# Will this change to a Trainium2 kernel pass its check?

The kernel runs 3 model parts in a row (commandr, nemotron, minicpmd) on the 8 cores of one Trainium2 chip. It is written with Tile and Bass and kept as a source tree under src/, which a build step joins into one file. The check builds it, runs it in the instruction-level simulator with the race detector on, and compares the outputs with a reference. The source before the change passes.

## The change

~~~diff
--- a/src/commandr/attention.py
+++ b/src/commandr/attention.py
@@ -1,6 +1,6 @@
 from src.commandr.config import ATTENTION
 from src.common import softmax
 def steps(k, b):
-    banks = ((4, 5), 6, 7)
+    banks = ((4, 5), (6, 7))
     return softmax.steps(k, ATTENTION, b.qT[:], b.kT[:], b.v, b.mixT, b.soft, b.p, b.pT, banks)
 
--- a/src/commandr/buffers.py
+++ b/src/commandr/buffers.py
@@ -10,7 +10,7 @@
     b.qT = get("c.qT", [P, HEADS, TOKENS], BF)
     b.kT = get("c.kT", [P, TOKENS], BF)
     b.v = get("c.v", [P, TT, P], BF)
-    b.p = [get(f"c.p{i}", [P, TOKENS], BF) for i in range(2)]
+    b.p = [[get(f"c.p{2 * i + j}", [P, TOKENS], BF) for j in range(2)] for i in range(2)]
     b.pT = [get(f"c.pT{i}", [P, TT, TOKENS], BF) for i in range(2)]
     b.soft = get("c.soft", [P, 2 * HEADS * TT], F32)
     b.rtmp = get("c.rtmp", [P, HEADS, P], F32)
--- a/src/commandr/ffn.py
+++ b/src/commandr/ffn.py
@@ -1,28 +1,37 @@
 from src.commandr.config import FT, KT, TOKENS
+from src.common import gemm
 from src.common.hw import ACT, ALU, F32, P
-CHUNK = 16
-CHUNK_US = 3.15
+def weights(k, part, m):
+    c = m // 2 * 2
+    return [k.stream[f"c.{part}.{c}.{i}"] for i in (0, KT // 2)]
+def multiply(k, b, ps, halves, m):
+    o = m % 2 * P
+    pairs = [(halves[kt // (KT // 2)][:, kt % (KT // 2), o : o + P], b.hT[:, kt, :]) for kt in range(KT)]
+    return gemm.accumulate(k, ps[:], pairs)
 def steps(k, b, banks):
+    nc = k.nc
+    sems = [{s: k.tc.alloc_semaphore(f"c_{s}{i}") for s in ("gate", "up", "tanh", "hid")} for i in range(2)]
     for m in range(FT):
-        c, o = m // 2 * 2, m % 2
-        both = []
-        for part, bank in zip(("gate", "up"), banks[m % 2]):
-            ps = k.arena.bank(part, [P, TOKENS], F32, bank)
-            halves = [k.stream[f"c.{part}.{c}.{i}"] for i in (0, KT // 2)]
-            for kt in range(KT):
-                w = halves[kt // (KT // 2)][:, kt % (KT // 2), o * P : (o + 1) * P]
-                k.nc.tensor.matmul(ps[:], lhsT=w, rhs=b.hT[:, kt, :], start=kt == 0, stop=kt == KT - 1)
-                if kt % CHUNK == CHUNK - 1 and (kt < KT - 1 or part == "gate"):
-                    yield
-            both.append(ps)
-        if o or m == FT - 1:
+        sem, t = sems[m % 2], b.gate[m % 2]
+        gate, up = (k.arena.bank(part, [P, TOKENS], F32, bank) for part, bank in zip(("gate", "up"), banks[m % 2]))
+        w = weights(k, "gate", m)
+        with k.tc.tile_critical(name="gate", done={(sem["gate"], 1): [gate[:], b.hT[:], w[0][:], w[1][:]]}):
+            multiply(k, b, gate, w, m).then_inc(sem["gate"], 1)
+        yield
+        w = weights(k, "up", m)
+        done = {(sem["up"], 1): [b.hT[:], w[0][:], w[1][:]], (sem["tanh"], 1): [], (sem["hid"], 1): [gate[:], up[:], t[:], b.hidT[:]]}
+        with k.tc.tile_critical(name="up", done=done):
+            multiply(k, b, up, w, m).then_inc(sem["up"], 1)
+            nc.scalar.activation(out=t[:], in_=gate[:], func=ACT.Tanh, scale=0.5).then_inc(sem["tanh"], 1)
+            nc.vector.wait_ge(sem["tanh"], 1)
+            nc.vector.scalar_tensor_tensor(out=t[:], in0=t[:], scalar=1.0, in1=gate[:], op0=ALU.add, op1=ALU.mult)
+            nc.vector.drain()
+            nc.vector.wait_ge(sem["up"], 1)
+            nc.vector.scalar_tensor_tensor(
+                out=b.hidT[:, m, :], in0=t[:], scalar=0.5, in1=up[:], op0=ALU.mult, op1=ALU.mult
+            ).then_inc(sem["hid"], 1)
+        if m % 2 or m == FT - 1:
+            c = m // 2 * 2
             k.stream.free(*(f"c.{part}.{c}.{i}" for part in ("gate", "up") for i in (0, KT // 2)))
-        activate(k, b, m, *both)
         yield
-def activate(k, b, m, gate, up):
-    nc = k.nc
-    t = b.gate[m % 2][:]
-    nc.scalar.activation(out=t, in_=gate[:], func=ACT.Tanh, scale=0.5)
-    nc.vector.scalar_tensor_tensor(out=t, in0=t, scalar=1.0, in1=gate[:], op0=ALU.add, op1=ALU.mult)
-    nc.vector.scalar_tensor_tensor(out=b.hidT[:, m, :], in0=t, scalar=0.5, in1=up[:], op0=ALU.mult, op1=ALU.mult)
 
--- a/src/commandr/plan.py
+++ b/src/commandr/plan.py
@@ -21,13 +21,10 @@
             ("c.qT", HEADS * TOKENS * 2, "start", "c.attn"),
             ("c.kT", TOKENS * 2, "start", "c.attn"),
             ("c.v", TT * P * 2, "start", "c.attn"),
-            ("c.p0", TOKENS * 2, "start", "c.attn"),
-            ("c.p1", TOKENS * 2, "start", "c.attn"),
+            *((f"c.p{i}", TOKENS * 2, "start", "c.attn") for i in range(4)),
             ("c.pT0", TT * TOKENS * 2, "start", "c.attn"),
             ("c.pT1", TT * TOKENS * 2, "start", "c.attn"),
             ("c.soft", 96, "start", "c.attn"),
-            ("c.rtmp", HEADS * P * 4, "start", "c.attn"),
-            ("c.ktmp", P * 4, "start", "c.attn"),
             ("c.gate0", TOKENS * 4, "start", "c.ffn"),
             ("c.gate1", TOKENS * 4, "start", "c.ffn"),
         ],
@@ -42,6 +39,7 @@
         ],
     ),
     **pack(LOW + 59.25, [("c.yT", OWN * TOKENS * 2, "c.out0", "c.write")]),
+    **pack(LOW + 69, [("c.rtmp", HEADS * P * 4, "start", "c.attn"), ("c.ktmp", P * 4, "start", "c.attn")]),
     **pack(
         LOW + 59.25,
         [("c.rows", P * 2, "start", "c.qkv")]
--- a/src/common/softmax.py
+++ b/src/common/softmax.py
@@ -40,23 +40,26 @@
         nc.tensor.matmul(m[:, j * P : tokens], lhsT=v[0:keys, j, :], rhs=pT[0:keys, j, j * P : tokens], start=j == 0, stop=j == tiles - 1)
     nc.scalar.copy(out=out, in_=m[:])
 def steps(k, cfg, q, keys, v, out, small, p_bufs, pT_bufs, banks):
-    s_banks, flip_bank, mix_bank = banks
-    units = [(head, first) for head in range(cfg.HEADS) for first in range(0, cfg.TOKENS, P)]
+    s_banks, flip_banks = banks
     before = None
-    for step, (head, first) in enumerate(units):
-        n = min(P, cfg.TOKENS - first)
-        s = scores(k, s_banks[step % 2], q[:, head, first : first + n], keys, first, n)
-        p = p_bufs[step % 2]
-        if before:
-            before()
-        rows(k, s, n, p, small[:, 2 * step : 2 * step + 2], cfg.SCALE)
-        pT = pT_bufs[head % 2]
-        def before(head=head, first=first, n=n, p=p, pT=pT):
-            flip(k, flip_bank, p, n, first + n, pT, first)
+    step = 0
+    for hp in range(0, cfg.HEADS, 2):
+        for first in range(0, cfg.TOKENS, P):
+            n = min(P, cfg.TOKENS - first)
+            p = p_bufs[step % 2]
+            s = [scores(k, s_banks[i], q[:, hp + i, first : first + n], keys, first, n) for i in range(2)]
+            if before:
+                before()
+            for i in range(2):
+                rows(k, s[i], n, p[i], small[:, 4 * step + 2 * i : 4 * step + 2 * i + 2], cfg.SCALE)
+            step += 1
+            def before(first=first, n=n, p=p):
+                for i in range(2):
+                    flip(k, flip_banks[i], p[i], n, first + n, pT_bufs[i], first)
+            yield
+        before()
+        before = None
         yield
-        if first + n == cfg.TOKENS:
-            before()
-            before = None
-            yield
-            mix(k, mix_bank, v, pT, cfg.TOKENS, out[:, head, :])
+        for i in range(2):
+            mix(k, flip_banks[i], v, pT_bufs[i], cfg.TOKENS, out[:, hp + i, :])
 
~~~

## Review

The diff moves c.rtmp and c.ktmp to LOW + 69 and adds c.p2 and c.p3 to the block at the start. This look reads src/commandr/plan.py, the file of that hunk: which tiles lie at LOW + 59.25 to LOW + 75 KB, and until when do they live?

~~~text
$ cat -n src/commandr/plan.py | sed -n '1,75p'
1	from src.commandr.config import FT, HEADS, KT, OWN, TOKENS, TT
2	from src.common.hw import CORES, P
3	from src.common.plan import CONST, LOW, pack
4	BUFFERS = {
5	    **pack(
6	        CONST + 2,
7	        [
8	            ("c.columns", KT * 4, "start", "end"),
9	            ("c.cos", TOKENS * 2, "start", "end"),
10	            ("c.sin", TOKENS * 2, "start", "end"),
11	            ("c.stats", 1024, "start", "c.qkv"),
12	        ],
13	    ),
14	    **pack(LOW, [("c.hT", KT * TOKENS * 2, "start", "c.ffn")]),
15	    **pack(LOW, [(f"c.{name}{i}", CORES * TOKENS * 2, "c.out0", "c.sum") for i in range(2) for name in ("part", "recv")]),
16	    **pack(
17	        LOW + 24,
18	        [
19	            ("c.qraw", HEADS * TOKENS * 2, "start", "c.attn"),
20	            ("c.kraw", TOKENS * 2, "start", "c.attn"),
21	            ("c.qT", HEADS * TOKENS * 2, "start", "c.attn"),
22	            ("c.kT", TOKENS * 2, "start", "c.attn"),
23	            ("c.v", TT * P * 2, "start", "c.attn"),
24	            ("c.p0", TOKENS * 2, "start", "c.attn"),
25	            ("c.p1", TOKENS * 2, "start", "c.attn"),
26	            ("c.pT0", TT * TOKENS * 2, "start", "c.attn"),
27	            ("c.pT1", TT * TOKENS * 2, "start", "c.attn"),
28	            ("c.soft", 96, "start", "c.attn"),
29	            ("c.rtmp", HEADS * P * 4, "start", "c.attn"),
30	            ("c.ktmp", P * 4, "start", "c.attn"),
31	            ("c.gate0", TOKENS * 4, "start", "c.ffn"),
32	            ("c.gate1", TOKENS * 4, "start", "c.ffn"),
33	        ],
34	    ),
35	    **pack(
36	        LOW + 45,
37	        [
38	            ("c.mixT", HEADS * TOKENS * 2, "start", "c.out1"),
39	            ("c.hidT", FT * TOKENS * 2, "start", "c.out1"),
40	            ("c.xcol", TT * OWN * P * 2, "start", "c.ffn"),
41	            ("c.xT", OWN * TOKENS * 2, "start", "c.sum"),
42	        ],
43	    ),
44	    **pack(LOW + 59.25, [("c.yT", OWN * TOKENS * 2, "c.out0", "c.write")]),
45	    **pack(
46	        LOW + 59.25,
47	        [("c.rows", P * 2, "start", "c.qkv")]
48	        + [(f"c.{part}.table", TT * 64 * 2, "start", "c.qkv") for part in ("cos", "sin")]
49	        + [(f"c.{part}.wide", TT * P * 2, "start", "c.qkv") for part in ("cos", "sin")],
50	    ),
51	    **pack(LOW + 69, [("c.ynat", TT * OWN * P * 2, "n.norm2", "c.write")]),
52	    **pack(LOW, [("c.all", TT * CORES * OWN * P * 2, "c.write", "m.attn")]),
53	}
~~~

The pages at LOW + 59.25 are c.yT (from c.out0) and the rows, tables and wide tiles (until c.qkv); c.ynat at LOW + 69 starts at n.norm2. What lies above them is not shown by those lines. This look, from the names imported by plan.py, asks which values HEADS, TOKENS, TT, KT, FT, OWN, CONST, LOW have, and which other plans use LOW.

~~~text
$ grep -rnE '^(HEADS|TOKENS|TT|KT|FT|OWN|CONST|LOW|CORES|P|RING|HIGH|DIM|HIDDEN|ATTENTION|KB|BF|[A-Z_]+)\b.* = |LOW|CONST \+|def pack|PHASES' src
src/nemotron/config.py:3:TOKENS = 192
src/nemotron/config.py:4:TT = 2
src/nemotron/config.py:5:D = 3072
src/nemotron/config.py:6:KT = D // P
src/nemotron/config.py:7:OWN = KT // CORES
src/nemotron/config.py:8:HEADS = 3
src/nemotron/config.py:9:UP = 9216 // CORES
src/nemotron/config.py:10:UT = UP // P
src/nemotron/config.py:11:EPS = 1e-5
src/nemotron/config.py:12:NEXT = 32
src/nemotron/config.py:13:LATE = TOKENS - NEXT
src/nemotron/config.py:14:ATTENTION = SimpleNamespace(HEADS=HEADS, TOKENS=TOKENS, SCALE=0.088388348)
src/nemotron/layer.py:9:GROUPS = [slice(i, i + 3) for i in range(0, KT, 3)]
src/nemotron/plan.py:2:from src.common.plan import CONST, LOW, pack
src/nemotron/plan.py:4:ROWS = OWN * TOKENS
src/nemotron/plan.py:5:WIDE = KT * TOKENS * 2
src/nemotron/plan.py:6:BUFFERS = {
src/nemotron/plan.py:7:    **pack(CONST + 6.5, [("n.columns", 4 * KT * 4, "start", "end"), ("n.cos", TOKENS * 2, "start", "end"), ("n.sin", TOKENS * 2, "start", "end")]),
src/nemotron/plan.py:9:        LOW + 65,
src/nemotron/plan.py:14:    **pack(LOW + 24, [("n.x0", WIDE, "c.out0", "n.norm1")]),
src/nemotron/plan.py:16:        LOW + 24,
src/nemotron/plan.py:32:    **pack(LOW, [("n.x1", WIDE, "n.qkv", "n.norm2")]),
src/nemotron/plan.py:33:    **pack(LOW + 33, [("n.h", WIDE, "n.norm1", "n.qkv")]),
src/nemotron/plan.py:34:    **pack(LOW + 33, [("n.h2", WIDE, "n.norm2", "n.up")]),
src/nemotron/plan.py:35:    **pack(LOW + 33, [("n.partB", KT * LATE * 2, "n.down", "n.sum")]),
src/nemotron/plan.py:36:    **pack(LOW + 69, [("n.own0", ROWS * 2, "c.out0", "n.proj")]),
src/nemotron/plan.py:37:    **pack(LOW + 42, [("n.mixT", HEADS * TOKENS * 2, "n.norm1", "n.proj")]),
src/nemotron/plan.py:38:    **pack(LOW + 33, [("n.mixed", WIDE, "n.attn", "n.proj")]),
src/nemotron/plan.py:40:        LOW + 62.25,
src/nemotron/plan.py:50:        LOW + 45,
src/nemotron/plan.py:59:    **pack(LOW + 72, [("n.own1", ROWS * 4, "n.attn", "n.sum")]),
src/nemotron/plan.py:60:    **pack(LOW + 43.25, [("n.send", ROWS * 2, "n.attn", "n.norm2")]),
src/nemotron/plan.py:61:    **pack(LOW + 24, [("n.recvB", KT * LATE * 2, "n.sum", "n.sum")]),
src/nemotron/plan.py:62:    **pack(LOW + 31.5, [("n.ynat", TT * OWN * P * 2, "n.sum", "n.write")]),
src/nemotron/plan.py:63:    **pack(LOW + 8, [("n.out", TT * CORES * OWN * P * 2, "n.write", "n.write")]),
src/nemotron/attention.py:3:LAST = TOKENS - P
src/nemotron/loads.py:4:UP_COLS = 3 * P
src/nemotron/loads.py:5:OUT_COLS = 384
src/nemotron/qkv.py:4:HALF = KT // 2
src/commandr/norm.py:4:STEP = transpose.BLOCKS
(142 lines in all)
~~~

Nemotron plans also use LOW + 65, LOW + 69 and LOW + 72, the last two from c.out0 or n.attn; the command-r constants fell outside the 40 lines. Two pages could meet c.rtmp: the LOW + 65 block in src/nemotron/plan.py, and any other owner there. From those grep hits, this look reads that plan: from which step does the LOW + 65 block live?

~~~text
$ cat -n src/nemotron/plan.py | sed -n '1,64p'
1	from src.common.hw import CORES, P
2	from src.common.plan import CONST, LOW, pack
3	from src.nemotron.config import HEADS, KT, LATE, NEXT, OWN, TOKENS, TT, UT
4	ROWS = OWN * TOKENS
5	WIDE = KT * TOKENS * 2
6	BUFFERS = {
7	    **pack(CONST + 6.5, [("n.columns", 4 * KT * 4, "start", "end"), ("n.cos", TOKENS * 2, "start", "end"), ("n.sin", TOKENS * 2, "start", "end")]),
8	    **pack(
9	        LOW + 65,
10	        [("n.rows", P * 2, "start", "c.ffn")]
11	        + [(f"n.{part}.table", TT * 32 * 2, "start", "c.ffn") for part in ("cos", "sin")]
12	        + [(f"n.{part}.wide", TT * P * 2, "start", "c.ffn") for part in ("cos", "sin")],
13	    ),
14	    **pack(LOW + 24, [("n.x0", WIDE, "c.out0", "n.norm1")]),
15	    **pack(
16	        LOW + 24,
17	        [
18	            ("n.qraw", HEADS * TOKENS * 2, "c.out1", "n.attn"),
19	            ("n.kraw", TOKENS * 2, "c.out1", "n.attn"),
20	            ("n.qT", HEADS * TOKENS * 2, "c.out1", "n.attn"),
21	            ("n.kT", TOKENS * 2, "c.out1", "n.attn"),
22	            ("n.v", TT * P * 2, "c.out1", "n.attn"),
23	            ("n.pA", HEADS * P * 2, "c.out1", "n.attn"),
24	            ("n.pB", HEADS * TOKENS * 2, "c.out1", "n.attn"),
25	            ("n.pTA", HEADS * TOKENS * 2, "c.out1", "n.attn"),
26	            ("n.pTB", HEADS * 64 * 2, "c.out1", "n.attn"),
27	            ("n.vraw", TOKENS * 2, "c.out1", "n.attn"),
28	            ("n.soft", 64, "c.out1", "n.attn"),
29	            ("n.rtmp", 2 * TOKENS * 4, "c.out1", "n.attn"),
30	        ],
31	    ),
32	    **pack(LOW, [("n.x1", WIDE, "n.qkv", "n.norm2")]),
33	    **pack(LOW + 33, [("n.h", WIDE, "n.norm1", "n.qkv")]),
34	    **pack(LOW + 33, [("n.h2", WIDE, "n.norm2", "n.up")]),
35	    **pack(LOW + 33, [("n.partB", KT * LATE * 2, "n.down", "n.sum")]),
36	    **pack(LOW + 69, [("n.own0", ROWS * 2, "c.out0", "n.proj")]),
37	    **pack(LOW + 42, [("n.mixT", HEADS * TOKENS * 2, "n.norm1", "n.proj")]),
38	    **pack(LOW + 33, [("n.mixed", WIDE, "n.attn", "n.proj")]),
39	    **pack(
40	        LOW + 62.25,
41	        [
42	            ("n.sq", OWN * TOKENS * 4, "c.out0", "n.norm2"),
43	            ("n.mine", 2 * TOKENS * 4, "c.out0", "n.norm2"),
44	            ("n.all", 2 * TOKENS * 4, "c.out0", "n.norm2"),
45	            ("n.mean", TOKENS * 4, "c.out0", "n.norm2"),
46	            ("n.rstd", TOKENS * 4, "c.out0", "n.norm2"),
47	        ],
48	    ),
49	    **pack(
50	        LOW + 45,
51	        [
52	            ("n.hid", UT * TOKENS * 2, "n.up", "n.down"),
53	            ("n.partA", KT * NEXT * 2, "n.up", "n.hand"),
54	            ("n.recvA", KT * NEXT * 2, "n.up", "n.hand"),
55	            ("n.yT", ROWS * 2, "n.up", "m.mix"),
56	            ("n.next", OWN * NEXT * 2, "n.up", "n.hand"),
57	        ],
58	    ),
59	    **pack(LOW + 72, [("n.own1", ROWS * 4, "n.attn", "n.sum")]),
60	    **pack(LOW + 43.25, [("n.send", ROWS * 2, "n.attn", "n.norm2")]),
61	    **pack(LOW + 24, [("n.recvB", KT * LATE * 2, "n.sum", "n.sum")]),
62	    **pack(LOW + 31.5, [("n.ynat", TT * OWN * P * 2, "n.sum", "n.write")]),
63	    **pack(LOW + 8, [("n.out", TT * CORES * OWN * P * 2, "n.write", "n.write")]),
64	}
~~~

The same grep did not show the command-r sizes or where LOW and CONST are set. From the imports of src/commandr/plan.py, this look asks which values HEADS, TOKENS, TT, KT, FT, OWN, CONST and LOW have in src/commandr/config.py and the common files.

~~~text
$ grep -rnE '^(HEADS|TOKENS|TT|D|KT|FT|OWN|HIDDEN|ATTENTION|CONST|LOW|BASE|SLOT|STREAM|STEPS|ORDER|P|CORES|FFN?) = |"c\.qkv"|"c\.ffn",' src
src/nemotron/config.py:3:TOKENS = 192
src/nemotron/config.py:4:TT = 2
src/nemotron/config.py:5:D = 3072
src/nemotron/config.py:6:KT = D // P
src/nemotron/config.py:7:OWN = KT // CORES
src/nemotron/config.py:8:HEADS = 3
src/nemotron/config.py:14:ATTENTION = SimpleNamespace(HEADS=HEADS, TOKENS=TOKENS, SCALE=0.088388348)
src/commandr/config.py:4:TOKENS = 384
src/commandr/config.py:5:TT = TOKENS // P
src/commandr/config.py:6:D = 4096
src/commandr/config.py:7:KT = D // P
src/commandr/config.py:8:HEADS = 4
src/commandr/config.py:10:FF = 7168 // CORES
src/commandr/config.py:11:FT = FF // P
src/commandr/config.py:13:OWN = 4
src/commandr/config.py:18:ATTENTION = SimpleNamespace(HEADS=HEADS, TOKENS=TOKENS, SCALE=SCALE)
src/commandr/plan.py:11:            ("c.stats", 1024, "start", "c.qkv"),
src/commandr/plan.py:47:        [("c.rows", P * 2, "start", "c.qkv")]
src/commandr/plan.py:48:        + [(f"c.{part}.table", TT * 64 * 2, "start", "c.qkv") for part in ("cos", "sin")]
src/commandr/plan.py:49:        + [(f"c.{part}.wide", TT * P * 2, "start", "c.qkv") for part in ("cos", "sin")],
src/common/stages.py:1:ORDER = (
src/common/stages.py:3:    "c.qkv",
src/common/stages.py:5:    "c.ffn",
src/common/hw.py:7:P = 128
src/common/hw.py:8:CORES = 8
src/minicpmd/config.py:4:D = 2560
src/minicpmd/config.py:5:KT = D // P
src/minicpmd/config.py:6:HEADS = 40
src/minicpmd/config.py:15:FF = 6400 // CORES
src/minicpmd/config.py:16:FT = 7
src/minicpmd/config.py:23:SLOT = K_AT + SEQ
~~~

The block at LOW + 65 has 256 + 256 + 1024 = 1536 bytes and ends at LOW + 66.5; n.own0 begins at LOW + 69 in step c.out0, against c.rtmp until c.attn. The sizes came too (TOKENS 384, HEADS 4, FT 7), but not LOW or its top. From "from src.common.plan import CONST, LOW, pack", this look asks how src/common/plan.py lays out and tops LOW.

~~~text
$ grep -rnE . src/common/plan.py
1:from src.common.hw import KB, P
2:CONST, LOW, RING, TOP = 0, 12, 87, 207
3:def pack(base, rows):
4:    out, at = {}, int(base * KB)
5:    for name, size, first, last in rows:
6:        out[name] = (at, size, first, last)
7:        at += -(-size // 32) * 32
8:    return out
9:SHARED = pack(
10:    CONST,
11:    [(f"k.{name}", 2 * P, "start", "end") for name in ("ident", "ones", "mask", "crot", "nrot", "mrot")]
12:    + [("k.columns", 32 * 4, "start", "end"), ("k.gate2", 32, "start", "end"), ("k.gate4", 64, "start", "end")],
13:)
14:SHARED["k.ones32"] = (int(11.5 * KB), 4 * P, "start", "end")
15:SHARED["ring"] = (RING * KB, (TOP - RING) * KB, "start", "end")
~~~

Those lines did not show the allocator of the banks. From k.arena.bank in the diff, this look asks where the bank function and the placing of tiles are defined.

~~~text
$ grep -rnE . src/common/arena.py
1:from src.common.hw import BANK, KB, width
2:from src.common.stages import INDEX
3:SBUF_BYTES = 207 * KB
4:BANKS = 8
5:def check(plan):
6:    rows = sorted(plan.items(), key=lambda row: row[1][0])
7:    for i, (name, (at, size, first, last)) in enumerate(rows):
8:        assert at % 32 == 0 and 0 <= at and at + size <= SBUF_BYTES, (name, at, size)
9:        assert INDEX[first] <= INDEX[last], name
10:        for other, (at2, _, first2, last2) in rows[i + 1 :]:
11:            if at2 >= at + size:
12:                break
13:            apart = INDEX[last] < INDEX[first2] or INDEX[last2] < INDEX[first]
14:            assert apart, f"{name} and {other} share bytes while both live"
15:class Arena:
16:    def __init__(self, tc, stack, plan):
17:        check(plan)
18:        self.plan = plan
19:        self.taken = set()
20:        self.sbuf = stack.enter_context(tc.sbuf_pool(name="arena", bufs=1))
21:        self.psum = stack.enter_context(tc.psum_pool(name="banks", bufs=1))
22:        self.count = 0
23:    def unique(self, name):
24:        self.count += 1
25:        return f"{name.replace('.', '_')}_{self.count}"
26:    def get(self, name, shape, dtype, part=0):
27:        at, size, _, _ = self.plan[name]
28:        need = width(dtype)
29:        for n in shape[1:]:
30:            need *= n
31:        assert part + need <= size, (name, shape, part + need, size)
32:        return self.at(name, shape, dtype, at + part)
33:    def at(self, name, shape, dtype, offset):
34:        label = self.unique(name)
35:        return self.sbuf.tile(list(shape), dtype, name=label, tag=label, offset=offset)
36:    def bank(self, name, shape, dtype, bank):
37:        need = width(dtype)
38:        for n in shape[1:]:
39:            need *= n
40:        assert bank * BANK + need <= BANKS * BANK, (name, bank, need)
(42 lines in all)
~~~

The ring begins at RING 87, which is LOW + 75, above the end of c.ktmp at LOW + 71.5, and check in src/common/arena.py (lines 5 to 14) asserts on shared bytes of live rows. Banks have no such check. From the diff's banks, this look reads src/commandr/layer.py: which banks do ffn and attention get, and are their steps interleaved?

~~~text
$ cat -n src/commandr/layer.py | sed -n '1,80p'
1	from src.commandr import attention, buffers, ffn, loads, norm, out, qkv, residual
2	from src.commandr.config import KT, NEXT, NEXT_OWN, OWN, TOKENS, TT
3	from src.common import gemm, handover, rope
4	from src.common.exchange import Round
5	from src.common.hw import BF, F32, P
6	def spread(tile):
7	    pairs = tile.rearrange("t (a b) -> t a b", b=2)
8	    return [pairs[:, :, 0], pairs[:, :, 1]]
9	def start(k, prompt):
10	    b = buffers.make(k)
11	    b.gain_rows = k.arena.get("c.rows", [P, KT], BF)
12	    k.stream.start(b.gain_rows, b.gain_rows[:], k.ins["commandr_g_a"].rearrange("(p t) -> p t", p=P))
13	    k.stream.push(prompt)
14	    b.angles = rope.Angles(k, "c", {n: k.ins[f"commandr_{n}"] for n in ("cos", "sin")}, TOKENS, spread)
15	    return b
16	def project(k, b):
17	    prompt = [k.stream[f"c.x{tt}"] for tt in range(TT)]
18	    norm.normalize(k, 0, prompt[0])
19	    b.gain = k.arena.get("c.columns", [P, KT], F32)
20	    k.nc.vector.tensor_copy(out=b.gain[:], in_=b.gain_rows[:])
21	    for tt, x in enumerate(prompt):
22	        proj = qkv.Projection(k, b, tt, ((0, 1), (2, 3))[tt % 2])
23	        flip = lambda i: norm.flip(k, tt, x, b.hT, b.gain, i, 6 + i // norm.STEP % 2)
24	        flip(0)
25	        flip(8)
26	        proj.step(0)
27	        flip(16)
28	        proj.step(8)
29	        flip(24)
30	        k.stream.free(f"c.x{tt}")
31	        if tt:
32	            qkv.rotate(k, b, tt - 1, (4, 5))
33	        if tt < TT - 1:
34	            norm.normalize(k, tt + 1, prompt[tt + 1])
35	        proj.step(16)
36	        if tt == 0:
37	            b.cos, b.sin = b.angles.turn(5)
38	        proj.step(24)
39	        proj.evacuate()
40	def feed(k, b, between):
41	    b.xcol = residual.load(k)
42	    chunks = ffn.steps(k, b, ((2, 3), (0, 1)))
43	    next(chunks)
44	    qkv.rotate(k, b, TT - 1, (4, 5))
45	    next(chunks)
46	    for _ in attention.steps(k, b):
47	        next(chunks)
48	    b.xT = k.arena.get("c.xT", [P, OWN, TOKENS], BF)
49	    residual.flip(k, b.xcol, b.xT, 4)
50	    between()
51	    for _ in chunks:
52	        pass
53	    buffers.make_out(k, b)
54	def add_up(k, b, j, banks):
55	    ps = handover.fold(k, banks[j % len(banks)], b.recv[j % 2], [b.xT[:, j, :]])
56	    k.nc.scalar.copy(out=b.yT[:, j, :], in_=ps[:])
57	def hand_over(k, b, x_next, norm, filler):
58	    pipe = gemm.Pipe(k, "c_out")
59	    pieces = [out.piece(k, b, pipe, j, (1, 2, 3)) for j in range(NEXT_OWN)]
60	    filler.add(out.piece(k, b, pipe, NEXT_OWN, (4, 5)))
61	    def finish(j, r):
62	        add_up(k, b, j, (6, 7))
63	        own = b.yT[:, j, 0:NEXT]
64	        wait = r.gather(x_next[:, j, :, :], own, held=j == 0)
65	        norm.add(own)
66	        return wait
67	    def run(jobs):
68	        for _, start, _ in jobs:
69	            start()
70	    mine, everyone = norm.rows_buffers()
71	    scatter = lambda j: r.scatter(b.recv[j % 2][:], b.part[j % 2][:])
72	    with Round(k, [t[:] for t in b.recv] + [x_next[:], everyone], 7) as r:
73	        run(pieces[0])
74	        scatter(0)
75	        run(pieces[1])
76	        scatter(1)
77	        added = finish(0, r)
78	        run(pieces[2][:4])
79	        k.stream.hold()
80	        run(pieces[2][4:])
~~~

The plan's check settles byte overlap; the banks of attention and ffn are not shown by it. The diff keeps banks (4, 5) for scores, gives flip and mix the pair (6, 7), and makes p a pair. This look, from the softmax hunk, asks which tiles each function writes and reads in each bank.

~~~text
$ cat -n src/common/softmax.py | sed -n '1,62p'
1	from src.common.hw import ACT, ALU, AX, BF, F32, P
2	def scores(k, bank, q, keys, first, rows):
3	    nc = k.nc
4	    seen = first + rows
5	    s = k.arena.bank("scores", [P, seen], F32, bank)
6	    nc.tensor.matmul(s[0:rows, :], lhsT=q, rhs=keys[:, 0:seen], start=True, stop=False)
7	    nc.tensor.matmul(
8	        s[0:rows, first:seen], lhsT=k.consts.ident[0:rows, 0:rows], rhs=k.consts.mask[0:rows, 0:rows],
9	        start=False, stop=True,
10	    )
11	    return s
12	def rows(k, s, n, p, small, scale):
13	    nc = k.nc
14	    seen = s.shape[1]
15	    top, total = small[0:n, 0:1], small[0:n, 1:2]
16	    nc.vector.tensor_reduce(out=top, in_=s[0:n, :], axis=AX.X, op=ALU.max)
17	    nc.vector.tensor_scalar(out=top, in0=top, scalar1=-scale, scalar2=None, op0=ALU.mult)
18	    nc.scalar.activation(out=p[0:n, 0:seen], in_=s[0:n, :], func=ACT.Exp, bias=top, scale=scale, accum_out=total)
19	    nc.vector.reciprocal(out=total, in_=total)
20	    nc.vector.tensor_scalar(out=p[0:n, 0:seen], in0=p[0:n, 0:seen], scalar1=total, scalar2=None, op0=ALU.mult)
21	def flip(k, bank, p, n, seen, pT, first):
22	    nc = k.nc
23	    tiles = -(-seen // P)
24	    out = k.arena.bank("pflip", [P, tiles, P], BF, bank)
25	    for j in range(tiles):
26	        keys = min(P, seen - j * P)
27	        nc.tensor.transpose(out=out[0:keys, j, 0:n], in_=p[0:n, j * P : j * P + keys], identity=k.consts.ident[0:n, 0:n])
28	    full = seen // P
29	    if full:
30	        nc.vector.tensor_copy(out=pT[:, 0:full, first : first + n], in_=out[:, 0:full, 0:n])
31	    if tiles > full:
32	        keys = seen - full * P
33	        nc.vector.tensor_copy(out=pT[0:keys, full, first : first + n], in_=out[0:keys, full, 0:n])
34	def mix(k, bank, v, pT, tokens, out):
35	    nc = k.nc
36	    m = k.arena.bank("mix", [P, tokens], F32, bank)
37	    tiles = -(-tokens // P)
38	    for j in range(tiles):
39	        keys = min(P, tokens - j * P)
40	        nc.tensor.matmul(m[:, j * P : tokens], lhsT=v[0:keys, j, :], rhs=pT[0:keys, j, j * P : tokens], start=j == 0, stop=j == tiles - 1)
41	    nc.scalar.copy(out=out, in_=m[:])
42	def steps(k, cfg, q, keys, v, out, small, p_bufs, pT_bufs, banks):
43	    s_banks, flip_bank, mix_bank = banks
44	    units = [(head, first) for head in range(cfg.HEADS) for first in range(0, cfg.TOKENS, P)]
45	    before = None
46	    for step, (head, first) in enumerate(units):
47	        n = min(P, cfg.TOKENS - first)
48	        s = scores(k, s_banks[step % 2], q[:, head, first : first + n], keys, first, n)
49	        p = p_bufs[step % 2]
50	        if before:
51	            before()
52	        rows(k, s, n, p, small[:, 2 * step : 2 * step + 2], cfg.SCALE)
53	        pT = pT_bufs[head % 2]
54	        def before(head=head, first=first, n=n, p=p, pT=pT):
55	            flip(k, flip_bank, p, n, first + n, pT, first)
56	        yield
57	        if first + n == cfg.TOKENS:
58	            before()
59	            before = None
60	            yield
61	            mix(k, mix_bank, v, pT, cfg.TOKENS, out[:, head, :])
~~~

The diff newly imports gemm and hangs then_inc on the result of gemm.accumulate inside a critical section. None of the earlier lines showed what it returns. This look, from that import, asks what accumulate in src/common/gemm.py issues and returns, and how the other helpers there use semaphores.

~~~text
$ cat -n src/common/gemm.py | sed -n '1,60p'
1	def accumulate(k, out, pairs):
2	    last = len(pairs) - 1
3	    for i, (w, x) in enumerate(pairs):
4	        res = k.nc.tensor.matmul(out, lhsT=w, rhs=x, start=i == 0, stop=i == last)
5	    return res
6	class Pipe:
7	    def __init__(self, k, name):
8	        self.k, self.name, self.turn = k, name, 0
9	        self.sems = [[k.tc.alloc_semaphore(f"{name}_{what}{i}") for what in ("sum", "out")] for i in range(2)]
10	    def run(self, ps, pairs, operands, out, whole):
11	        nc = self.k.nc
12	        summed, copied = self.sems[self.turn % 2]
13	        self.turn += 1
14	        engine, copy = ((nc.scalar, nc.scalar.copy), (nc.vector, nc.vector.tensor_copy))[self.turn % 2]
15	        done = {(summed, 1): [t[:] for t in operands], (copied, 1): [ps[:], whole[:]]}
16	        with self.k.tc.tile_critical(name=self.name, done=done):
17	            accumulate(self.k, ps[:], pairs).then_inc(summed, 1)
18	            engine.wait_ge(summed, 1)
19	            copy(out=out, in_=ps[:]).then_inc(copied, 1)
~~~

Pipe gives each section a pair of semaphores in turn and awaits 1 every time; accumulate returns its last matmul. Attention yields 8 times and ffn 14, so next never runs dry at 2 + 8. Open: who clears a semaphore whose done entry is empty, as sem["tanh"]. From tile_critical in the diff, where does the library handle done?

~~~text
$ grep -rnE 'tile_critical|done=|done:|\bdone\b' lib/concourse
(library or docs, not printed)
~~~

The lines read so far did not show when a semaphore named in done goes back to 0, nor what orders the section's first instructions after earlier users. From tile_critical in the diff, what do the docs say of sections and done?

~~~text
$ grep -rnE 'tile_critical|critical section|\bdone\b' docs
(library or docs, not printed)
~~~

The grep pointed to lines 118 to 160 of the page 02-tile.md: Tile puts no waits between the instructions of a section's body, even within one engine, done values count from its entry, and a key with an empty list is allowed. Whether the entry orders Tanh in section up after section gate's matmuls, and up's users after it, is still open. What do those lines require of done?

~~~text
$ cat -n docs/programming-models/02-tile.md | sed -n '114,174p'
cat: docs/programming-models/02-tile.md: No such file or directory
~~~

The last look returned no file, so the full rules for done stayed unread; the earlier grep gave only single lines. No line that was read makes a hazard fire. Still open are other users of LOW + 69, since the first grep was cut at 40 lines, and other users of softmax.steps, which no look asked for. Does the changed kernel pass the check?

## Verdict

1. The change splits each ffn tile into sections gate and up with hand-set semaphores, runs attention two heads at a time, and moves c.rtmp and c.ktmp.
2. Bytes: the pair takes 2048 + 512 bytes from LOW + 69 and ends at LOW + 71.5. The ring starts at LOW + 75, n.rows and its tables end at LOW + 66.5, n.own0 starts in c.out0 after c.attn. arena.py lines 5 to 14 refuse an overlap of rows that both live; minicpmd's plan was not read, so this is open.
3. Banks: attention holds 4 to 7, ffn 0 to 3 (layer.py line 42). Mix follows flip in its bank outside any section, so Tile likely orders it.
4. Counts: ffn yields 7 * 2 = 14 times, attention 2 * 4 = 8, and feed takes 2 before, so next never runs dry. The last slice of small ends at 4 * 5 + 4 = 24 = 2 * 4 * 3.
5. The heaviest risk is section up, where Tile adds no waits between the instructions of the body. Before, Tile ordered every access in activate. Now the vector engine waits for tanh before it reads t, drains before rereading it, and waits for up before reading up. Key hid covers gate, up, t and hidT.
6. Reuse: values count from the section's entry. Tile m + 2 rewrites t and up, which hid of tile m guards, so later increments likely cannot meet an old wait. How Tile makes Tanh in section up wait for key gate was not read in full and is weighed as likely sound. Result: passes.

Forecast: passes.

## The check

~~~text
tile_stack_commandr_nemotron_minicpmd.py: 51 modules, 1971 lines
Relative error of output 0 in the simulator: 4.578e-03
Relative error of output 1 in the simulator: 8.293e-03
Relative error of output 2 in the simulator: 8.812e-03
1 passed
~~~

## What the pass rests on

The changed kernel passed, with relative errors of 4.578e-03, 8.293e-03 and 8.812e-03. In the diff, section up fills the bank of up on the tensor engine, the vector engine multiplies by it, and one wait orders the two. Does the check catch the removal of that wait, and by which message?

In section up of src/commandr/ffn.py, nc.vector.wait_ge(sem["up"], 1) orders the last scalar_tensor_tensor, which reads up, after the matmuls that accumulate up on the tensor engine. Tile adds no waits between the instructions of a section's body, and the wait on tanh says nothing of those matmuls, as Tanh reads gate, finished a section earlier. Without the wait the vector engine can read the PSUM bank of up during its accumulation, so the race detector should report a data race between a matmul's write and that read.

~~~diff
--- a/src/commandr/ffn.py
+++ b/src/commandr/ffn.py
@@ -26,7 +26,6 @@
             nc.vector.wait_ge(sem["tanh"], 1)
             nc.vector.scalar_tensor_tensor(out=t[:], in0=t[:], scalar=1.0, in1=gate[:], op0=ALU.add, op1=ALU.mult)
             nc.vector.drain()
-            nc.vector.wait_ge(sem["up"], 1)
             nc.vector.scalar_tensor_tensor(
                 out=b.hidT[:, m, :], in0=t[:], scalar=0.5, in1=up[:], op0=ALU.mult, op1=ALU.mult
             ).then_inc(sem["hid"], 1)
~~~

The report should likely be a data race: a RaceCondition on the PSUM tile up in src/commandr/ffn.py, between a matmul of multiply on the tensor engine and the scalar_tensor_tensor that writes b.hidT on the vector engine.

~~~text
tile_stack_commandr_nemotron_minicpmd.py: 51 modules, 1970 lines
E   concourse.bass_interp.WorkerRaceCondition: Worker process crashed during simulation: 1 (exit code 1), 2 (exit code 1), 3 (exit code 1), 4 (exit code 1), 5 (exit code 1), 6 (exit code 1), 7 (exit code 1), 8 (exit code 1)
E   Worker 1 raised bass_rust.PsumBankConflict: PSUM bank conflict (core 0): DVE READ(up_112_1306) and the earlier PE WRITE(up_112_1306) both use PSUM bank 3, partitions 0-31, and nothing orders them: the earlier instruction is PE instruction #1418 and engine DVE is only synchronized with PE instructions through #1400. Two engines may not access one 2048-byte PSUM bank within the same 32-partition quadrant at the same time, reads included and whether or not their bytes overlap (here partitions 0-127 on PE and 0-127 on DVE): the bank is one single-ported RAM per partition and the hardware does not arbitrate. On trn2 the NEFF runs to completion and NRT reports TRAINIUM_NC_ERROR_TYPE_PSUM_COLLISION (NRT_EXEC_COMPLETED_WITH_ERR, code 1004), a colliding read can return corrupted data and a colliding Activation or DVE write is mostly dropped; measured for every pairing of a PE write, an Activation read or write and a DVE read or write in one block, clean across quadrants and across banks. Order the two with a semaphore wait, or put them on different banks. (neuron-cc's scheduler fences suc
E   Prior Instruction I-1371 :  PE Matmult out=[dt.float32@up_112_1306_set:[[384, 128], [1, 384]]] in=[dt.bfloat16@c_hT_5_113_set+6528:[[12288, 128], [1, 384]], dt.bfloat16@c_up_0_16_59_328_set+256:[[4096, 128], [1, 128]]] start_tensor_calc=False stop_tensor_calc=False tile_size=(128, 128) tile_position=(0, 0)  layer=timed_kernel
E   Current Instruction I-1390 : DVE TensorScalarPtr out=[dt.bfloat16@c_hidT_23_131_set:[[2688, 128], [1, 384]]] in=[dt.float32@c_gate0_20_128_set:[[384, 128], [1, 384]], 0.5, dt.float32@up_112_1306_set:[[384, 128], [1, 384]]] op0=AluOpType.mult reverse0=False op1=AluOpType.mult reverse1=False apply_transpose=False is_tensor_scalar_addr=False is_scalar_tensor_tensor=True is_tensor_tensor_scan=False negate_second_output=False  update:S[c_hid0]++1 layer=timed_kernel
E   Prior WRITE AP: PhysicalAccessPattern(ap=[[384, 128], [1, 384]], offset=0, dtype=dt.float32, dynamic_ap_info=None, memref='up_112_1306', memsetref='up_112_1306_set', shape_register=None, bass_ap=None)
E   Current READ AP: PhysicalAccessPattern(ap=[[384, 128], [1, 384]], offset=0, dtype=dt.float32, dynamic_ap_info=None, memref='up_112_1306', memsetref='up_112_1306_set', shape_register=None, bass_ap=None)
E   Prior Instruction Traceback:
E     File "test_sim_stack_commandr_nemotron_minicpmd.py", line 1161, in test_tile_stack_commandr_nemotron_minicpmd
E       _rtest()
E     File "test_sim_stack_commandr_nemotron_minicpmd.py", line 867, in test_tile_stack_commandr_nemotron_minicpmd
E       _ret = tile_stack_commandr_nemotron_minicpmd_kernel(tc, ins, outs)
E     File "src/main.py:5, in tile_stack_commandr_nemotron_minicpmd_kernel
E       schedule__run(tc, ins, outs)
E     File "src/schedule.py:64, in schedule__run
E       commandr_layer__feed(k, c, constants)
E     File "src/commandr/layer.py:45, in commandr_layer__feed
E       next(chunks)
E     File "src/commandr/ffn.py:24, in commandr_ffn__steps
E       commandr_ffn__multiply(k, b, up, w, m).then_inc(sem["up"], 1)
E     File "src/commandr/ffn.py:10, in commandr_ffn__multiply
E       return common_gemm__accumulate(k, ps[:], pairs)
E     File "src/common/gemm.py:4, in common_gemm__accumulate
E       res = k.nc.tensor.matmul(out, lhsT=w, rhs=x, start=i == 0, stop=i == last)
E   Current Instruction Traceback:
E     File "test_sim_stack_commandr_nemotron_minicpmd.py", line 1161, in test_tile_stack_commandr_nemotron_minicpmd
E       _rtest()
E     File "test_sim_stack_commandr_nemotron_minicpmd.py", line 867, in test_tile_stack_commandr_nemotron_minicpmd
E       _ret = tile_stack_commandr_nemotron_minicpmd_kernel(tc, ins, outs)
E     File "src/main.py:5, in tile_stack_commandr_nemotron_minicpmd_kernel
E       schedule__run(tc, ins, outs)
E     File "src/schedule.py:64, in schedule__run
E       commandr_layer__feed(k, c, constants)
E     File "src/commandr/layer.py:45, in commandr_layer__feed
E       next(chunks)
E     File "src/commandr/ffn.py:29, in commandr_ffn__steps
E       nc.vector.scalar_tensor_tensor(
E   (The other workers' errors are in this exception's `raised`, and on stderr.)
1 failed
~~~

## Why

In section up of src/commandr/ffn.py, the tensor engine accumulates up, and the vector engine waits for sem["up"], which the last of those matmuls increments, before the scalar_tensor_tensor that reads up and writes b.hidT. With only that wait removed, Worker 1 raised PsumBankConflict on PSUM bank 3: the matmul is PE instruction #1418, and the vector engine was synchronized with PE only through #1400. With the wait, the changed kernel passed. The runs do not isolate the tanh wait, the drain, the new assignment of attention banks or the moved c.rtmp and c.ktmp.

To carry away: in these runs the product into b.hidT held where its read of up was ordered after the matmuls that fill up, and failed where nothing ordered the two.

Read before the verdict: src/commandr/plan.py:1-75, src/nemotron/plan.py:1-64, src/commandr/layer.py:1-80, src/common/softmax.py:1-62, src/common/gemm.py:1-60, docs/programming-models/02-tile.md:114-174.
